# Will this change to a Trainium2 kernel pass its check?

The kernel runs 3 model parts in a row (f5, fnetb, gmlpl) on the 8 cores of one Trainium2 chip. It is written with Tile and Bass and kept as a source tree under src/, which a build step joins into one file. The check builds it, runs it in the instruction-level simulator with the race detector on, and compares the outputs with a reference. The source before the change passes.

## The change

~~~diff
--- a/src/common/consts.py
+++ b/src/common/consts.py
@@ -6,7 +6,7 @@
     Slot("c.zero", (128, 512), BF16, "start", "end"),
     Slot("c.turn", (128, 128), BF16, "start", "f5.qkv"),
     Slot("c.eps", (128, 2), F32, "start", "end"),
-    Slot("c.half", (2, 128), BF16, "start", "fb.down0"),
+    Slot("c.half", (2, 128), BF16, "start", "fb.mix1"),
     Slot("c.avg", (128, 128), F32, "start", "end"),
     Slot("c.dif", (128, 128), F32, "start", "end"),
 ]
--- a/src/common/pe.py
+++ b/src/common/pe.py
@@ -4,6 +4,9 @@
     for i, (lhs, rhs) in enumerate(pairs):
         done = k.nc.tensor.matmul(out, lhsT=lhs, rhs=rhs, start=start and i == 0, stop=stop and i == last)
     return done
+def seed(k, out, rows):
+    for i, x in enumerate(rows):
+        k.nc.tensor.matmul(out, lhsT=k["c.idb"][:], rhs=x, start=i == 0, stop=False)
 def transpose(k, out, in_):
     n = in_.shape[0]
     return k.nc.tensor.transpose(out, in_, k["c.idb"][:n, :n])
--- a/src/f5/hand.py
+++ b/src/f5/hand.py
@@ -1,10 +1,11 @@
 def store_next(k):
     k.exchange.store([(k.outs[0].rearrange("(j p) c -> p j c", p=128)[:, 2:6, 0:768], k["fb.x0"][:])])
-def send(k):
-    y, side, low = k["f5.y"], k["f5.side"], k["f5.low"]
-    parts = [(lambda r, j=j: side[16 * r : 16 * r + 16, j, :], y[16 * j : 16 * j + 16, 768:1024]) for j in range(4)]
-    parts += [(lambda r, j=j: low[16 * r : 16 * r + 16, j, :], y[64 + 16 * j : 80 + 16 * j, :]) for j in range(2)]
-    k.exchange.to_root([side[:], low[:]], parts)
+def send_side(k):
+    y, side = k["f5.y"], k["f5.side"]
+    k.exchange.to_root([side[:]], [(lambda r, j=j: side[16 * r : 16 * r + 16, j, :], y[16 * j : 16 * j + 16, 768:1024]) for j in range(4)])
+def send_low(k):
+    y, low = k["f5.y"], k["f5.low"]
+    k.exchange.to_root([low[:]], [(lambda r, j=j: low[16 * r : 16 * r + 16, j, :], y[64 + 16 * j : 80 + 16 * j, :]) for j in range(2)])
 def store(k):
     out = k.outs[0].rearrange("(j p) c -> p j c", p=128)
     k.exchange.store([(out[:, 2:6, 768:1024], k["f5.side"][:]), (out[:, 0:2, :], k["f5.low"][:])])
--- a/src/fnetb/ffn.py
+++ b/src/fnetb/ffn.py
@@ -1,6 +1,6 @@
 from src.common import bias
-from src.common.ctx import ACT, ALU
-from src.common.pe import accumulate, transpose
+from src.common.ctx import ACT
+from src.common.pe import accumulate, seed, transpose
 from src.fnetb.config import HALF, KD, KH, OWN, W_DOWN, W_UP
 CUTS = ((0, 8), (8, KH))
 def enter(k):
@@ -19,11 +19,11 @@
 def bend(k, hid, bank, cut):
     src = bank[:, 0, : OWN * (cut[1] - cut[0])].rearrange("p (m t) -> p m t", t=OWN)
     return k.tables.activate(hid[:, slice(*cut), :], src, ACT.Gelu_apprx_tanh)
-def down(k, n, hid, bank, tiles, last=KH - 1):
+def down(k, n, hid, bank, tiles, ours=False):
     for t in tiles:
         for h in range(2):
             done = k.nc.tensor.matmul(
-                bank[64 * h : 64 * h + 64, 0, :HALF], lhsT=hid[:, t, :], rhs=W_DOWN[n].view(k, t, HALF * h, HALF), start=t == 0, stop=t == last
+                bank[64 * h : 64 * h + 64, 0, :HALF], lhsT=hid[:, t, :], rhs=W_DOWN[n].view(k, t, HALF * h, HALF), start=t == 0 and not ours, stop=t == KH - 1 and not ours
             )
     return done
 def theirs(k, n):
@@ -40,7 +40,7 @@
             last = down(k, n, k["fb.hidU"], total, range(*cut))
         pipe.mark("pe", last)
     return total
-def run(k, n):
+def run(k, n, residual):
     for i, cut in enumerate(CUTS):
         bank = k.arena.bank("fb.hid", i)
         up(k, n, k["fb.x1T"], bank, cut)
@@ -50,7 +50,8 @@
         copy(out=give[:, cut], in_=total[:, 0, cut])
     k.exchange.to_partner([(k["fb.take"][:], give[:])])
     ours = k.arena.bank("fb.ours")
-    down(k, n, k["fb.hidT"], ours, range(KH), last=None)
+    seed(k, ours[:, 0, :HALF], [x[:] for x in residual])
+    down(k, n, k["fb.hidT"], ours, range(KH), ours=True)
     nc.tensor.matmul(ours[:, 0, :HALF], lhsT=k["c.idb"][:], rhs=k["fb.take"][:], start=False, stop=True)
-    nc.vector.tensor_tensor(out=k["fb.z"][:], in0=ours[:, 0, :HALF], in1=k["fb.res"][:], op=ALU.add)
+    return ours[:, 0, :HALF]
 
--- a/src/fnetb/hand.py
+++ b/src/fnetb/hand.py
@@ -5,7 +5,7 @@
         cut = slice(384 * h, 384 * h + 384)
         k.exchange.gather([(k["fb.x0"][:, :, cut], y[0:64, cut], BY_TOKEN)], i=16)
     for h in range(2):
-        k.nc.vector.tensor_copy(out=k["fb.own"][64 * h : 64 * h + 64, :], in_=y[0:64, 384 * h : 384 * h + 384])
+        k.nc.vector.tensor_copy(out=k["fb.first"][64 * h : 64 * h + 64, :], in_=y[0:64, 384 * h : 384 * h + 384])
 def again(k):
     for h in range(2):
         out = k["fb.x1"][:, :, 384 * h : 384 * h + 384]
--- a/src/fnetb/mix.py
+++ b/src/fnetb/mix.py
@@ -1,5 +1,4 @@
-from src.common.ctx import ALU
-from src.common.pe import accumulate, transpose
+from src.common.pe import accumulate, seed, transpose
 from src.fnetb.config import HALF, KD, W_COS, W_SIN
 def prepare(k):
     ps = k.arena.bank("fb.cst")[:, 0, :].rearrange("p (j c) -> p j c", c=128)
@@ -19,13 +18,15 @@
         for h in range(2):
             k.nc.tensor.matmul(
                 ps[64 * h : 64 * h + 64, :], lhsT=k["fb.ab"][:, c, 64 * s : 64 * s + 64], rhs=w.view(k, c, HALF * h, HALF),
-                start=c + s == 0, stop=c == KD - 1 and s == 1,
+                start=False, stop=c == KD - 1 and s == 1,
             )
-def run(k, n):
+def begin(k, own):
+    ps = k.arena.bank("fb.channels")[:, 0, :HALF]
+    seed(k, ps, [x[:] for x in own])
+    return ps
+def run(k, n, ps):
     for c in range(KD):
         tokens(k, n, c)
-    ps = k.arena.bank("fb.channels")[:, 0, :HALF]
     for c in range(KD):
         channels(k, ps, c)
-    return k.nc.vector.tensor_tensor(out=k["fb.z"][:], in0=ps, in1=k["fb.own"][:], op=ALU.add)
 
--- a/src/fnetb/norm.py
+++ b/src/fnetb/norm.py
@@ -1,26 +1,28 @@
 from src.common.ctx import ACT, ALU
 from src.common.norm import moments
 from src.common.pe import warm
-def run(k, name, out16, out32=None, shift=None):
-    nc, z, st = k.nc, k["fb.z"], k["fb.stat"]
-    moments(k, st[:, 6:8], st[:, 0:6].unsqueeze(1), [z[:]])
+def run(k, name, z, out16, out32=None, shift=None):
+    nc, st = k.nc, k["fb.stat"]
+    moments(k, st[:, 6:8], st[:, 0:6].unsqueeze(1), [z])
     ps = k.arena.bank("fb.moments")[:, 0, :]
     nc.tensor.matmul(ps[:, 0:2], lhsT=k["c.avg"][:], rhs=st[:, 6:8], start=True, stop=True)
     nc.tensor.matmul(ps[:, 2:3], lhsT=k["c.dif"][:], rhs=st[:, 6:7], start=True, stop=True)
     warm(k, 1.1, "fb.warm2")
-    nc.vector.tensor_copy(out=st[:, 9:11], in_=ps[:, 1:3])
-    nc.vector.scalar_tensor_tensor(
-        out=st[:, 11:12], in0=st[:, 10:11], scalar=st[:, 10:11], in1=st[:, 9:10], op0=ALU.mult, op1=ALU.add
-    )
-    k.tables.activate(st[:, 12:13], st[:, 11:12], ACT.Sqrt, bias=k["c.eps"][:, 0:1])
+    nc.scalar.activation(out=st[:, 11:12], in_=ps[:, 2:3], func=ACT.Square)
+    nc.vector.tensor_scalar(out=st[:, 10:11], in0=ps[:, 1:2], scalar1=k["c.eps"][:, 0:1], scalar2=None, op0=ALU.add)
+    k.tables.activate(st[:, 12:13], st[:, 11:12], ACT.Sqrt, bias=st[:, 10:11])
     if name[0] == "a":
         k.tables.swap(ACT.Gelu_apprx_tanh)
     xg = k["fb.xg"]
-    nc.vector.scalar_tensor_tensor(
-        out=xg[:], in0=z[:], scalar=ps[:, 0:1], in1=k[f"fb.g_{name}"][:], op0=ALU.subtract, op1=ALU.mult
-    )
+    nc.vector.scalar_tensor_tensor(out=xg[:], in0=z, scalar=ps[:, 0:1], in1=k[f"fb.g_{name}"][:], op0=ALU.subtract, op1=ALU.mult)
     nc.vector.reciprocal(out=st[:, 12:13], in_=st[:, 12:13])
     for out, add in ((out16, k[f"fb.b_{name}"][:]), (out32, shift)):
         if out is not None:
             nc.vector.scalar_tensor_tensor(out=out, in0=xg[:], scalar=st[:, 12:13], in1=add, op0=ALU.mult, op1=ALU.add)
+def split(k, name, x, high=None):
+    if high is None:
+        high = k[f"{name}h"]
+        k.nc.scalar.copy(out=high[:], in_=x[:])
+    k.nc.vector.tensor_tensor(out=k[f"{name}l"][:], in0=x[:], in1=high[:], op=ALU.subtract)
+    return high, k[f"{name}l"]
 
--- a/src/fnetb/plan.py
+++ b/src/fnetb/plan.py
@@ -5,16 +5,19 @@
     *W_SIN.slots("f5.attend", "fb.mix1"),
     Slot("fb.ct", (128, 512), BF16, "f5.attend", "f5.hand"),
     Slot("fb.cst", (128, 4, 128), BF16, "f5.down", "fb.mix1"),
-    Slot("fb.vec", (2, 10, HALF), BF16, "f5.attend", "fb.down0"),
+    Slot("fb.vec", (2, 10, HALF), BF16, "f5.attend", "fb.mix1"),
     *[Slot(f"fb.{v}_{n}", (128, HALF), BF16, "f5.proj", "fb.down1") for v in "gb" for n in NORMS],
     *W_UP[0].slots("f5.attend", "fb.up0"),
-    *W_DOWN[0].slots("f5.attend", "fb.down0", "f5.proj", (2, 3, 4, 5)),
-    *W_UP[1].slots("f5.proj", "fb.up1", "f5.up", (2,)),
+    *W_DOWN[0].slots("f5.proj", "fb.down0"),
+    *W_UP[1].slots("f5.proj", "fb.up1", "fb.mix0", (2,)),
     *W_DOWN[1].slots("fb.mix0", "fb.down1", "fb.mix1", (4, 5)),
     *[Slot(f"fb.x{n}", (128, 4, 768), BF16, first, last) for n, first, last in ((0, "f5.attend", "g.out"), (1, "f5.hand", "fb.mix1"))],
-    Slot("fb.own", (128, HALF), F32, "f5.hand", "fb.mix1"),
+    Slot("fb.first", (128, HALF), BF16, "f5.hand", "fb.mix0"),
+    Slot("fb.own", (128, HALF), F32, "fb.down0", "fb.mix1"),
+    Slot("fb.ownl", (128, HALF), BF16, "fb.down0", "fb.mix1"),
+    Slot("fb.resh", (128, HALF), BF16, "fb.mix0", "fb.down1"),
+    Slot("fb.resl", (128, HALF), BF16, "fb.mix0", "fb.down1"),
     Slot("fb.ab", (128, KD, 128), BF16, "fb.mix0", "fb.mix1"),
-    Slot("fb.z", (128, HALF), F32, "fb.mix0", "fb.down1"),
     Slot("fb.stat", (128, 16), F32, "fb.mix0", "fb.down1"),
     Slot("fb.xg", (128, HALF), F32, "fb.mix0", "fb.down1"),
     Slot("fb.xa", (128, HALF), BF16, "fb.mix0", "fb.down1"),
--- a/src/gmlpl/inner.py
+++ b/src/gmlpl/inner.py
@@ -57,17 +57,18 @@
         nc.vector.scalar_tensor_tensor(out=at, in0=k["g.total"][:], scalar=st[:, j, MEAN : MEAN + 1], in1=ps, op0=ALU.mult, op1=ALU.subtract)
         nc.vector.scalar_tensor_tensor(out=at, in0=at, scalar=st[:, j, NEG : NEG + 1], in1=k["g.rest"][:], op0=ALU.mult, op1=ALU.add)
         k.tables.activate(at, at, ACT.Gelu_apprx_tanh)
+    k.tables.swap(ACT.Sqrt)
     for j in range(2):
         nc.vector.bn_stats(out=k["g.bn"][:, j, :], in_=v[:, j, :])
     k.exchange.gather([(k["g.bns"][:], k["g.bn"][:], "R p j s -> S p j R s")])
-def other_half(k):
+def other_norm(k):
     nc, st = k.nc, k["g.stat"]
     for j in range(2):
         center(k, k["g.xn"][:, j, :], k["g.x"][:, j, :], st[:, j, MEAN : MEAN + 1], st[:, j, RS : RS + 1])
     flip(k, k["g.xn"], k["g.hT"], [nc.scalar.copy, nc.vector.tensor_copy, nc.scalar.copy])
+def other_half(k):
     for m in range(KC):
         ps = k.arena.bank("g.u", m)[:, 0, :256]
         accumulate(k, ps, [(k["g.wuf"][:, t, 128 * m : 128 * m + 128], k["g.hT"][:, t, :]) for t in range(KX)])
         k.tables.activate(k["g.uT"][:, m, :], ps, ACT.Gelu_apprx_tanh, bias=k["g.bu"][:, m : m + 1])
-    k.tables.swap(ACT.Sqrt)
 
--- a/src/gmlpl/outer.py
+++ b/src/gmlpl/outer.py
@@ -1,17 +1,18 @@
 import concourse.bass as bass
 from src.common import bias
-from src.common.ctx import ALU
+from src.common.ctx import ACT, ALU
 from src.common.norm import center, rstd
-from src.common.pe import accumulate, warm
+from src.common.pe import accumulate
 from src.gmlpl.config import KC, W_OUT, column
-def gate(k):
+def stats(k):
     nc, st = k.nc, k["g.stat"]
     for j in range(2):
         nc.vector.bn_aggr(out=st[:, j, 0:2], in_=k["g.bns"][:, j, :, :])
-    rstd(k, st[:, :, 2:3], st[:, :, 1:2], k["c.eps"][:, 1:2])
+    rstd(k, st[:, :, 2:3], st[:, :, 1:2], k["c.eps"][:, 1:2], ACT.Gelu_apprx_tanh)
     for j in range(2):
         center(k, k["g.vn"][:, j, :], k["g.v"][:, j, :], st[:, j, 0:1], st[:, j, 2:3])
-    warm(k, 1.2, "g.warm3")
+def gate(k):
+    nc = k.nc
     for m in range(KC):
         ps = k.arena.bank("g.side", m)[:, 0, :256]
         accumulate(k, ps, [(k["g.vn"][:, j, 128 * m : 128 * m + 128], k["g.wpT"][:, j, :]) for j in range(2)])
--- a/src/gmlpl/plan.py
+++ b/src/gmlpl/plan.py
@@ -1,16 +1,16 @@
 from src.common.arena import BF16, F32, Banks, Slot
 from src.gmlpl.config import CH, KC, KD, KX, N_ROWS, W_OUT, W_U, W_V
 SLOTS = [
-    *W_U.slots("fb.mix1", "fb.down1"),
-    *W_V.slots("fb.down0", "fb.mix1"),
+    *W_U.slots("fb.up1", "fb.down1"),
+    *W_V.slots("fb.mix0", "fb.mix1"),
     *W_OUT.slots("fb.down1", "g.out"),
-    Slot("g.rows", (32, 128), BF16, "f5.attend", "f5.hand"),
-    Slot("g.cols", (128, N_ROWS), F32, "f5.hand", "g.out"),
-    Slot("g.wp", (128, 2, 256), BF16, "f5.attend", "f5.hand"),
-    Slot("g.wpT", (128, 2, 256), BF16, "f5.hand", "g.out"),
-    Slot("g.ones", (128, 128), BF16, "f5.hand", "fb.mix1"),
-    Slot("g.pos", (128, 256), F32, "f5.hand", "f5.hand"),
-    Slot("g.add", (128, KC, 256), F32, "f5.hand", "g.out"),
+    Slot("g.rows", (32, 128), BF16, "f5.attend", "fb.mix1"),
+    Slot("g.cols", (128, N_ROWS), F32, "fb.mix1", "g.out"),
+    Slot("g.wp", (128, 2, 256), BF16, "f5.attend", "fb.mix1"),
+    Slot("g.wpT", (128, 2, 256), BF16, "fb.mix1", "g.out"),
+    Slot("g.ones", (128, 128), BF16, "fb.mix1", "fb.mix1"),
+    Slot("g.pos", (128, 256), F32, "fb.mix1", "fb.mix1"),
+    Slot("g.add", (128, KC, 256), F32, "fb.mix1", "g.out"),
     Slot("g.x", (128, 2, 768), BF16, "fb.down0", "g.out"),
     Slot("g.x8", (128, 2, 1024), BF16, "g.in", "g.out"),
     Slot("g.stat", (128, 2, 32), F32, "g.in", "g.out"),
@@ -39,14 +39,12 @@
 BANKS = {
     "g.wpT": Banks((6,), 1, BF16),
     "g.cols": Banks((7,)),
-    "g.add": Banks((0, 6)),
+    "g.add": Banks((0, 7)),
     "g.xT": Banks((0, 1, 2), 1, BF16),
     "g.warm": Banks((5,)),
     "g.rows": Banks((5, 6)),
     "g.v": Banks((3, 4)),
     "g.u": Banks((5, 6, 7)),
-    "g.warm2": Banks((4,)),
-    "g.warm3": Banks((7,)),
     "g.side": Banks((0, 1, 2)),
     "g.part": Banks((3, 4, 5, 6)),
     "g.sum": Banks((7,)),
--- a/src/schedule.py
+++ b/src/schedule.py
@@ -18,7 +18,7 @@
 ORDER += [f"fb.{stage}{n}" for n in range(2) for stage in ("mix", "up", "down")] + ["g.in", "g.out", "end"]
 SLOTS = consts.SLOTS + bias.SLOTS + stream.SLOTS + plan.SLOTS + fb_plan.SLOTS + g_plan.SLOTS
 BANKS = plan.BANKS | fb_plan.BANKS | g_plan.BANKS
-TAIL = ("fb.y1T", "fb.take", "g.x", "g.bns", "fb.out", "g.parts", "g.out")
+TAIL = ("fb.y1T", "f5.low", "fb.take", "g.x", "g.bns", "fb.out", "g.parts", "g.out")
 ENGINES = {getattr(mybir.EngineType, name) for name in ("PE", "Activation", "DVE", "Pool", "SP")}
 def run(k):
     with k.tc.sbuf_pool(name="arena", bufs=1) as sbuf, k.tc.psum_pool(name="banks", bufs=1) as psum:
@@ -45,11 +45,10 @@
     g_load.small(k)
     fb_load.fourier(k)
     fb_load.up(k, 0)
-    fb_load.down(k, 0, (0, 1))
     attend.run(k)
     k.stream.pause(k.exchange.last)
-    fb_load.down(k, 0, (2, 3, 4, 5))
-    fb_load.up(k, 1, (0, 1))
+    fb_load.down(k, 0)
+    fb_load.up(k, 1, (0,))
     k.exchange.ready(*(k[name][:] for name in ("f5.g2T", "f5.take", "fb.x0")), sends=5)
     position.mask(k)
     proj.gate(k, 0)
@@ -57,51 +56,58 @@
     proj.run(k)
     ffn.run(k)
     k.stream.pause(arrived=k["f5.g2T"][0:1, 0, 0:1])
-    fb_load.up(k, 1, (2,))
+    fb_load.up(k, 1, (1,))
     fb_hand.enter(k)
     k.stream.pause(arrived=k["fb.x0"][0:1, 0, 0:1])
-    k.exchange.ready(*(k[name][:] for name in ("fb.y1T", "fb.take", "f5.side", "f5.low", "fb.x1")), sends=5)
+    k.exchange.ready(*(k[name][:] for name in ("fb.y1T", "f5.side", "fb.take", "fb.x1")), sends=5)
     fb_mix.prepare(k)
-    fb_load.spread(k, 1)
-    position.prepare(k)
-    position.added(k)
+    warm(k, 3.2, "fb.warm")
 def fnetb(k):
+    own = [k["fb.first"]]
     for n in range(2):
-        fb_mix.run(k, n)
+        z = fb_mix.begin(k, own)
+        fb_mix.run(k, n, z)
         if n == 0:
-            fb_load.down(k, 1, (0, 1, 2, 3))
-            hand.store_next(k)
+            fb_load.up(k, 1, (2,))
+            fb_load.down(k, 1, (0, 1))
+            g_load.half(k, "v")
         else:
             fb_load.down(k, 1, (4, 5))
-            g_load.half(k, "u")
-        fb_norm.run(k, f"a{n}", k["fb.xa"][:], k["fb.res"][:], k["fb.bb"][:, n, :])
+            hand.store_next(k)
+        fb_norm.run(k, f"a{n}", z, k["fb.xa"][:], k["fb.res"][:], k["fb.bb"][:, n, :])
         fb_ffn.enter(k)
-        fb_ffn.run(k, n)
-        k.stream.pause(arrived=k["fb.take"][0:1, 0:1])
+        residual = fb_norm.split(k, "fb.res", k["fb.res"])
+        hand.send_low(k) if n else hand.send_side(k)
+        k.stream.pause(arrived=k["fb.y1T"][0:1, 0, 0:1])
+        g_load.half(k, "u") if n else fb_load.down(k, 1, (2, 3))
+        z = fb_ffn.run(k, n, residual)
         if n == 0:
-            g_load.half(k, "v")
-            hand.send(k)
-            fb_norm.run(k, "b0", k["fb.x2"][:], k["fb.own"][:], k["fb.b_b0"][:])
+            fb_norm.run(k, "b0", z, k["fb.x2"][:], k["fb.own"][:], k["fb.b_b0"][:])
             fb_hand.again(k)
+            own = fb_norm.split(k, "fb.own", k["fb.own"], k["fb.x2"])
             k.stream.pause(arrived=k["fb.x1"][0:1, 0, 0:1])
-            k.exchange.ready(*(k[name][:] for name in TAIL), sends=8)
+            k.exchange.ready(*(k[name][:] for name in TAIL), sends=9)
+            position.prepare(k)
+            fb_load.spread(k, 1)
             inner.prepare_v(k)
-            warm(k, 1.5, "fb.warm")
+            position.added(k)
         else:
-            hand.store(k)
-            fb_norm.run(k, "b1", k["fb.x2"][:])
+            fb_norm.run(k, "b1", z, k["fb.x2"][:])
             fb_hand.leave(k)
             k.stream.pause(arrived=k["g.x"][0:1, 0, 0:1])
             g_load.out(k)
             inner.prepare_u(k)
-            warm(k, 1.5, "g.warm")
+            warm(k, 2.0, "g.warm")
 def gmlpl(k):
     inner.gate_half(k)
     fb_hand.send(k)
     k.stream.pause(arrived=k["g.bns"][0:1, 0, 0, 0:1].bitcast(BF16))
     fb_hand.store(k)
+    hand.store(k)
+    inner.other_norm(k)
+    outer.residual(k)
+    outer.stats(k)
     inner.other_half(k)
-    outer.residual(k)
     outer.gate(k)
     outer.project(k)
     outer.finish(k)
~~~

## Review

The change moves slot lifetimes, splits one send to the root into send_side and send_low, and reorders fnetb and gmlpl. What does src/schedule.py fix for order, stages, readiness counts and streams before the change?

~~~text
$ cat -n src/schedule.py | sed -n '1,80p'
1	from concourse import mybir
2	from src.common import bias, consts, pipeline, stream
3	from src.common.arena import BF16, Arena, BankRing
4	from src.common.exchange import Exchange
5	from src.common.pe import warm
6	from src.common.tables import Tables
7	from src.f5 import attend, ffn, front, hand, load, plan, proj, qkv
8	from src.fnetb import ffn as fb_ffn
9	from src.fnetb import hand as fb_hand
10	from src.fnetb import load as fb_load
11	from src.fnetb import mix as fb_mix
12	from src.fnetb import norm as fb_norm
13	from src.fnetb import plan as fb_plan
14	from src.gmlpl import inner, outer, position
15	from src.gmlpl import load as g_load
16	from src.gmlpl import plan as g_plan
17	ORDER = ["start", "f5.front", "f5.qkv", "f5.attend", "f5.proj", "f5.up", "f5.down", "f5.hand"]
18	ORDER += [f"fb.{stage}{n}" for n in range(2) for stage in ("mix", "up", "down")] + ["g.in", "g.out", "end"]
19	SLOTS = consts.SLOTS + bias.SLOTS + stream.SLOTS + plan.SLOTS + fb_plan.SLOTS + g_plan.SLOTS
20	BANKS = plan.BANKS | fb_plan.BANKS | g_plan.BANKS
21	TAIL = ("fb.y1T", "fb.take", "g.x", "g.bns", "fb.out", "g.parts", "g.out")
22	ENGINES = {getattr(mybir.EngineType, name) for name in ("PE", "Activation", "DVE", "Pool", "SP")}
23	def run(k):
24	    with k.tc.sbuf_pool(name="arena", bufs=1) as sbuf, k.tc.psum_pool(name="banks", bufs=1) as psum:
25	        k.arena = Arena(sbuf, psum, SLOTS, BANKS, ORDER)
26	        k.exchange, k.stream, k.tables, k.pipe = Exchange(k.tc), stream.Stream(k), Tables(k), pipeline.Pipeline(k)
27	        with k.tc.manual_schedule(engines=ENGINES):
28	            f5(k)
29	            fnetb(k)
30	            gmlpl(k)
31	def f5(k):
32	    consts.identity(k)
33	    load.first(k)
34	    k.exchange.ready(k["f5.modrows"][:])
35	    bias.clear(k)
36	    front.run(k)
37	    load.second(k)
38	    qkv.run(k, BankRing(k.arena, "f5.ring"))
39	    load.biases(k)
40	    load.small(k)
41	    fb_load.biases(k)
42	    g_load.biases(k)
43	    fb_load.rows(k)
44	    fb_load.vectors(k)
45	    g_load.small(k)
46	    fb_load.fourier(k)
47	    fb_load.up(k, 0)
48	    fb_load.down(k, 0, (0, 1))
49	    attend.run(k)
50	    k.stream.pause(k.exchange.last)
51	    fb_load.down(k, 0, (2, 3, 4, 5))
52	    fb_load.up(k, 1, (0, 1))
53	    k.exchange.ready(*(k[name][:] for name in ("f5.g2T", "f5.take", "fb.x0")), sends=5)
54	    position.mask(k)
55	    proj.gate(k, 0)
56	    fb_load.spread(k, 0)
57	    proj.run(k)
58	    ffn.run(k)
59	    k.stream.pause(arrived=k["f5.g2T"][0:1, 0, 0:1])
60	    fb_load.up(k, 1, (2,))
61	    fb_hand.enter(k)
62	    k.stream.pause(arrived=k["fb.x0"][0:1, 0, 0:1])
63	    k.exchange.ready(*(k[name][:] for name in ("fb.y1T", "fb.take", "f5.side", "f5.low", "fb.x1")), sends=5)
64	    fb_mix.prepare(k)
65	    fb_load.spread(k, 1)
66	    position.prepare(k)
67	    position.added(k)
68	def fnetb(k):
69	    for n in range(2):
70	        fb_mix.run(k, n)
71	        if n == 0:
72	            fb_load.down(k, 1, (0, 1, 2, 3))
73	            hand.store_next(k)
74	        else:
75	            fb_load.down(k, 1, (4, 5))
76	            g_load.half(k, "u")
77	        fb_norm.run(k, f"a{n}", k["fb.xa"][:], k["fb.res"][:], k["fb.bb"][:, n, :])
78	        fb_ffn.enter(k)
79	        fb_ffn.run(k, n)
80	        k.stream.pause(arrived=k["fb.take"][0:1, 0:1])
~~~

The result fixed the order of stages and the readiness lists: the changed list after the fb.x0 pause drops f5.low, and TAIL gains f5.low with sends=9. How does src/common/exchange.py count sends, announce readiness and make a sender wait?

~~~text
$ cat -n src/common/exchange.py | sed -n '1,80p'
1	import concourse.bass as bass
2	from concourse import mybir
3	from concourse.replica_groups import CoreAddress, get_dma_mask_from_physical, logical_to_physical_core_id
4	from src.common.ctx import CORES
5	from src.common.order import until
6	ALL = [list(range(CORES))]
7	ROOT = 0
8	def rank_of(arm):
9	    return arm.logical % CORES
10	def route(arm, rank):
11	    target = logical_to_physical_core_id(arm.logical - rank_of(arm) + rank, arm.node_id_4)
12	    at = CoreAddress.from_physical(target)
13	    return dict(pid=at.pnc, routing_id=at.rid, dma_engine_mask=get_dma_mask_from_physical(arm.pa.phys, target))
14	class Exchange:
15	    def __init__(self, tc):
16	        self.tc, self.block, self.cc, self.sent, self.last = tc, None, None, 0, None
17	    def ready(self, *outs, sends=1):
18	        self.block = self.tc.collective(replica_groups=ALL, shared_outs=list(outs), sems=sends)
19	        self.cc, self.sent = self.block.__enter__(), 0
20	    def _send(self, parts, how, sizes, behind=None):
21	        got, inc = self.cc.sems[self.sent], 0
22	        for out, mine, pattern in parts:
23	            inc += self.cc.remote_dma_broadcast_einops(out, mine, remote_sem=got, sizes=sizes, **{how: pattern})
24	            if behind is not None:
25	                until(self, self.cc.last_trigger.ins, behind)
26	        self.last = self.cc.last_trigger
27	        self.cc.wait_inc(got, inc, acquire=[out for out, _, _ in parts])
28	        self._next()
29	    def _next(self):
30	        self.sent += 1
31	        if self.sent == len(self.cc.sems):
32	            self.block.__exit__(None, None, None)
33	    def gather(self, parts, behind=None, **sizes):
34	        self._send(parts, "repeat", sizes, behind)
35	    def arms(self, *engines):
36	        for arm in self.tc.SwitchCoreId([getattr(mybir.EngineType, e) for e in engines], n=128):
37	            yield arm, rank_of(arm)
38	    def to_partner(self, parts):
39	        got = self.cc.sems[self.sent]
40	        for arm, rank in self.arms("Pool"):
41	            how = route(arm, rank ^ 1)
42	            assert how["dma_engine_mask"] == 0xFFFF
43	            to = dict(rid=how["routing_id"], pnc=how["pid"], write_sem=got.sem)
44	            pieces = [([bass.Src(mine)], [bass.Dst(out, **to)]) for out, mine in parts]
45	            self.cc.remote_dma_fused([bass.RemoteDMATransfer(dma_engine_mask=0xFFFF, pieces=pieces)])
46	        self.cc.wait_inc(got, 16, acquire=[out for out, _ in parts])
47	        self._next()
48	    def to_root(self, outs, parts, own=True):
49	        got = self.cc.sems[self.sent]
50	        for arm, rank in self.arms("Pool"):
51	            how = route(arm, ROOT)
52	            if own or rank != ROOT:
53	                to = dict(rid=how["routing_id"], pnc=how["pid"], write_sem=got.sem)
54	                pieces = [([bass.Src(mine)], [bass.Dst(view(rank), **to)]) for view, mine in parts]
55	                self.cc.remote_dma_fused([bass.RemoteDMATransfer(dma_engine_mask=how["dma_engine_mask"], pieces=pieces)])
56	            if rank == ROOT:
57	                base, node = arm.logical - rank, arm.node_id_4
58	                cores = [logical_to_physical_core_id(base + r, node) for r in range(CORES) if own or r != ROOT]
59	                self.cc.wait_inc(got, sum(get_dma_mask_from_physical(c, arm.pa.phys).bit_count() for c in cores), acquire=list(outs))
60	        self._next()
61	    def store(self, parts):
62	        for _, rank in self.arms("SP"):
63	            for out, in_ in parts if rank == ROOT else ():
64	                self.tc.nc.sync.dma_start(out=out, in_=in_)
65	    def scatter(self, parts, **sizes):
66	        self._send(parts, "rearrange", sizes)
~~~

The change also moves slot lifetimes. How does src/common/arena.py place slots and banks, and who may share bytes?

~~~text
$ cat -n src/common/arena.py | sed -n '1,80p'
1	import random
2	from dataclasses import dataclass
3	from concourse import mybir
4	F32, BF16 = mybir.dt.float32, mybir.dt.bfloat16
5	SBUF_BYTES = 206 * 1024
6	BANK_BYTES = 2048
7	WIDTH = {F32: 4, BF16: 2}
8	@dataclass(frozen=True)
9	class Slot:
10	    name: str
11	    shape: tuple
12	    dtype: object
13	    first: str
14	    last: str
15	    @property
16	    def nbytes(self):
17	        size = WIDTH[self.dtype]
18	        for n in self.shape[1:]:
19	            size *= n
20	        return -(-size // 32) * 32
21	def pack(slots, index):
22	    at, done = {}, []
23	    for s in slots:
24	        lo, hi = index[s.first], index[s.last]
25	        spot = 0
26	        for a, b in sorted((a, b) for a, b, i, j in done if i <= hi and lo <= j):
27	            if spot + s.nbytes <= a:
28	                break
29	            spot = max(spot, b)
30	        if spot + s.nbytes > SBUF_BYTES:
31	            return None
32	        at[s.name] = spot
33	        done.append((spot, spot + s.nbytes, lo, hi))
34	    return at
35	def place(slots, order):
36	    index = {stage: i for i, stage in enumerate(order)}
37	    for i, stage in enumerate(order):
38	        live = sum(s.nbytes for s in slots if index[s.first] <= i <= index[s.last])
39	        assert live <= SBUF_BYTES, f"{stage} needs {live} bytes of {SBUF_BYTES}"
40	    for seed in range(400):
41	        noise = random.Random(seed)
42	        span = {s.name: (index[s.last] - index[s.first] + 1) * (1 + (noise.random() if seed else 0)) for s in slots}
43	        at = pack(sorted(slots, key=lambda s: (-span[s.name], -s.nbytes)), index)
44	        if at:
45	            return at
46	    raise AssertionError("no packing found: shorten the life of some slots")
47	@dataclass(frozen=True)
48	class Banks:
49	    firsts: tuple
50	    count: int = 1
51	    dtype: object = F32
52	class Arena:
53	    def __init__(self, sbuf, psum, slots, banks, order):
54	        self.sbuf, self.psum, self.banks = sbuf, psum, banks
55	        self.slots = {s.name: s for s in slots}
56	        assert len(self.slots) == len(slots), "two slots have the same name"
57	        self.at = place(slots, order)
58	        self.live = {}
59	    def __getitem__(self, name):
60	        if name not in self.live:
61	            s, flat = self.slots[name], name.replace(".", "_")
62	            self.live[name] = self.sbuf.tile(list(s.shape), s.dtype, name=flat, tag=flat, offset=self.at[name])
63	        return self.live[name]
64	    def bank(self, use, i=0):
65	        b = self.banks[use]
66	        first = b.firsts[i % len(b.firsts)]
67	        name = f"bank{first}_{b.count}_{'f' if b.dtype == F32 else 'h'}"
68	        shape = [128, b.count, BANK_BYTES // WIDTH[b.dtype]]
69	        return self.psum.tile(shape, b.dtype, name=name, tag=name, offset=first * BANK_BYTES)
70	class BankRing:
71	    def __init__(self, arena, use):
72	        self.arena, self.use, self.turn = arena, use, 0
73	    def next(self):
74	        self.turn += 1
75	        return self.arena.bank(self.use, self.turn - 1)
~~~

exchange.py lines 17-32 give each send its own semaphore and close the block when the sends are used up; arena.py lines 59-63 create a slot's tile at its first access, at the offset that line 57 placed by stage lifetimes. Which sends does src/fnetb/hand.py make, so that the counts 5 and 9 can be checked?

~~~text
$ cat -n src/fnetb/hand.py | sed -n '1,60p'
1	BY_TOKEN = "R (j i) c -> S (R i) j c"
2	def enter(k):
3	    y = k["f5.y"]
4	    for h in range(2):
5	        cut = slice(384 * h, 384 * h + 384)
6	        k.exchange.gather([(k["fb.x0"][:, :, cut], y[0:64, cut], BY_TOKEN)], i=16)
7	    for h in range(2):
8	        k.nc.vector.tensor_copy(out=k["fb.own"][64 * h : 64 * h + 64, :], in_=y[0:64, 384 * h : 384 * h + 384])
9	def again(k):
10	    for h in range(2):
11	        out = k["fb.x1"][:, :, 384 * h : 384 * h + 384]
12	        k.exchange.gather([(out, k["fb.x2"][64 * h : 64 * h + 64, :], BY_TOKEN)], i=16)
13	def leave(k):
14	    x2 = k["fb.x2"]
15	    k.exchange.gather([(k["g.x"][:, :, 384 * h : 384 * h + 384], x2[64 * h + 32 : 64 * h + 64, :], BY_TOKEN) for h in range(2)], i=16)
16	def send(k):
17	    out, x2 = k["fb.out"], k["fb.x2"]
18	    parts = [
19	        (lambda r, j=j, h=h: out[16 * r : 16 * r + 16, j, 384 * h : 384 * h + 384], x2[64 * h + 16 * j : 64 * h + 16 * j + 16, :])
20	        for h in range(2) for j in range(2)
21	    ]
22	    k.exchange.to_root([out[:]], parts)
23	def store(k):
24	    out = k.outs[1].rearrange("(j p) c -> p j c", p=128)
25	    k.exchange.store([(out[:, 2:4, :], k["g.x"][:]), (out[:, 0:2, :], k["fb.out"][:])])
~~~

The earlier lines left open how the tail consumes its sends. In what order do lines 80 to 120 of src/schedule.py run the stages before the change?

~~~text
$ cat -n src/schedule.py | sed -n '80,120p'
80	        k.stream.pause(arrived=k["fb.take"][0:1, 0:1])
81	        if n == 0:
82	            g_load.half(k, "v")
83	            hand.send(k)
84	            fb_norm.run(k, "b0", k["fb.x2"][:], k["fb.own"][:], k["fb.b_b0"][:])
85	            fb_hand.again(k)
86	            k.stream.pause(arrived=k["fb.x1"][0:1, 0, 0:1])
87	            k.exchange.ready(*(k[name][:] for name in TAIL), sends=8)
88	            inner.prepare_v(k)
89	            warm(k, 1.5, "fb.warm")
90	        else:
91	            hand.store(k)
92	            fb_norm.run(k, "b1", k["fb.x2"][:])
93	            fb_hand.leave(k)
94	            k.stream.pause(arrived=k["g.x"][0:1, 0, 0:1])
95	            g_load.out(k)
96	            inner.prepare_u(k)
97	            warm(k, 1.5, "g.warm")
98	def gmlpl(k):
99	    inner.gate_half(k)
100	    fb_hand.send(k)
101	    k.stream.pause(arrived=k["g.bns"][0:1, 0, 0, 0:1].bitcast(BF16))
102	    fb_hand.store(k)
103	    inner.other_half(k)
104	    outer.residual(k)
105	    outer.gate(k)
106	    outer.project(k)
107	    outer.finish(k)
~~~

The change alters down, run and the final addition in src/fnetb/ffn.py. Which sends does the file make?

~~~text
$ cat -n src/fnetb/ffn.py | sed -n '1,60p'
1	from src.common import bias
2	from src.common.ctx import ACT, ALU
3	from src.common.pe import accumulate, transpose
4	from src.fnetb.config import HALF, KD, KH, OWN, W_DOWN, W_UP
5	CUTS = ((0, 8), (8, KH))
6	def enter(k):
7	    tr = k.arena.bank("fb.x1T")[:, 0, :].rearrange("p (k t) -> p k t", t=128)
8	    for c in range(3):
9	        transpose(k, tr[:, c, :], k["fb.xa"][:, 128 * c : 128 * c + 128])
10	    out = k["fb.x1T"][:].rearrange("p (h c) t -> p h c t", h=2)
11	    k.nc.vector.tensor_copy(out=out, in_=tr[:, :3, :].rearrange("p c (h t) -> p h c t", h=2))
12	    k.exchange.to_partner([(k["fb.y1T"][:], k["fb.x1T"][:])])
13	def up(k, n, x, bank, cut):
14	    for m in range(*cut):
15	        out = bank[:, 0, OWN * (m - cut[0]) : OWN * (m - cut[0]) + OWN]
16	        pairs = [(W_UP[n].view(k, t, 128 * m, 128), x[:, t, :]) for t in range(KD)]
17	        last = accumulate(k, out, [bias.column(k, f"fb.up{n}", OWN, 128 * m)] + pairs)
18	    return last
19	def bend(k, hid, bank, cut):
20	    src = bank[:, 0, : OWN * (cut[1] - cut[0])].rearrange("p (m t) -> p m t", t=OWN)
21	    return k.tables.activate(hid[:, slice(*cut), :], src, ACT.Gelu_apprx_tanh)
22	def down(k, n, hid, bank, tiles, last=KH - 1):
23	    for t in tiles:
24	        for h in range(2):
25	            done = k.nc.tensor.matmul(
26	                bank[64 * h : 64 * h + 64, 0, :HALF], lhsT=hid[:, t, :], rhs=W_DOWN[n].view(k, t, HALF * h, HALF), start=t == 0, stop=t == last
27	            )
28	    return done
29	def theirs(k, n):
30	    pipe, banks, total = k.pipe, [k.arena.bank("fb.hid", 2 + i) for i in range(2)], k.arena.bank("fb.theirs")
31	    tiles = [k["fb.y1T"], k["fb.hidU"], k["c.idb"], k["c.bias"], *W_UP[n].tiles_of(k), *W_DOWN[n].tiles_of(k), *banks, total]
32	    with pipe.section(tiles):
33	        ready = []
34	        for bank, cut in zip(banks, CUTS):
35	            pipe.wait("act", pipe.mark("pe", up(k, n, k["fb.y1T"], bank, cut)))
36	            ready.append(pipe.mark("act", bend(k, k["fb.hidU"], bank, cut)))
37	        k.tables.swap(ACT.Sqrt)
38	        for mark, cut in zip(ready, CUTS):
39	            pipe.wait("pe", mark)
40	            last = down(k, n, k["fb.hidU"], total, range(*cut))
41	        pipe.mark("pe", last)
42	    return total
43	def run(k, n):
44	    for i, cut in enumerate(CUTS):
45	        bank = k.arena.bank("fb.hid", i)
46	        up(k, n, k["fb.x1T"], bank, cut)
47	        bend(k, k["fb.hidT"], bank, cut)
48	    total, give, nc = theirs(k, n), k["fb.give"], k.nc
49	    for copy, cut in ((nc.scalar.copy, slice(0, 160)), (nc.vector.tensor_copy, slice(160, HALF))):
50	        copy(out=give[:, cut], in_=total[:, 0, cut])
51	    k.exchange.to_partner([(k["fb.take"][:], give[:])])
52	    ours = k.arena.bank("fb.ours")
53	    down(k, n, k["fb.hidT"], ours, range(KH), last=None)
54	    nc.tensor.matmul(ours[:, 0, :HALF], lhsT=k["c.idb"][:], rhs=k["fb.take"][:], start=False, stop=True)
55	    nc.vector.tensor_tensor(out=k["fb.z"][:], in0=ours[:, 0, :HALF], in1=k["fb.res"][:], op=ALU.add)
~~~

The change calls position.added after inner.prepare_v, and residual and stats before other_half. Which tiles does src/gmlpl/inner.py read, and which send does it make?

~~~text
$ cat -n src/gmlpl/inner.py | sed -n '1,75p'
1	from src.common import bias
2	from src.common.ctx import ACT, ALU
3	from src.common.norm import center, moments
4	from src.common.pe import accumulate, transpose
5	from src.gmlpl.config import CH, KC, KD, KX, W_U, W_V, column
6	MEAN, VAR, RS, NEG = 24, 25, 26, 27
7	def fold(k, w, out):
8	    vector, extra = k.nc.vector, k["g.extra"]
9	    for t in range(KX):
10	        if t + KX < KD:
11	            vector.tensor_scalar_mul(extra[:], w.view(k, t + KX, 0, CH), column(k, "g_a0", t + KX))
12	            vector.scalar_tensor_tensor(
13	                out=out[:, t, :], in0=w.view(k, t, 0, CH), scalar=column(k, "g_a0", t), in1=extra[:], op0=ALU.mult, op1=ALU.add
14	            )
15	        else:
16	            vector.tensor_scalar_mul(out[:, t, :], w.view(k, t, 0, CH), column(k, "g_a0", t))
17	def prepare_v(k):
18	    nc, shift = k.nc, k["g.shift"]
19	    fold(k, W_V, k["g.wvf"])
20	    nc.vector.tensor_copy(out=shift[:], in_=k["g.cols"][:, 8:16])
21	    total, rest = (k.arena.bank("g.rows", i)[:, 0, :CH] for i in range(2))
22	    accumulate(k, rest, [(shift[:, t : t + 1].broadcast_to([128, 128]), W_V.view(k, t, 0, CH)) for t in range(KD)] + [bias.pair(k, "g.v", 128, 0, CH)])
23	    nc.scalar.copy(out=k["g.rest"][:], in_=rest)
24	    accumulate(k, total, [(k["g.ones"][:], k["g.wvf"][:, t, :]) for t in range(KX)])
25	    nc.scalar.copy(out=k["g.total"][:], in_=total)
26	def prepare_u(k):
27	    fold(k, W_U, k["g.wuf"])
28	    ps = k.arena.bank("g.cols")[:, 0, :KC]
29	    for m in range(KC):
30	        accumulate(k, ps[:, m : m + 1], [(W_U.view(k, t, 128 * m, 128), k["g.shift"][:, t : t + 1]) for t in range(KD)])
31	    k.nc.vector.tensor_tensor(out=k["g.bu"][:], in0=ps, in1=k["g.cols"][:, 22 : 22 + KC], op=ALU.add)
32	def flip(k, x, out, evacuate):
33	    for b in range(KX // 2):
34	        ps = k.arena.bank("g.xT", b)[:, 0, :].rearrange("p (c t) -> p c t", t=256)
35	        for c in range(2):
36	            for j in range(2):
37	                transpose(k, ps[:, c, 128 * j : 128 * j + 128], x[:, j, 256 * b + 128 * c : 256 * b + 128 * c + 128])
38	        evacuate[b](out=out[:, 2 * b : 2 * b + 2, :], in_=ps[:, :2, :])
39	def stats(k):
40	    st, x = k["g.stat"], k["g.x"]
41	    for j in range(2):
42	        raw = st[:, j, 0:18].rearrange("p (c s) -> p c s", s=6)
43	        moments(k, st[:, j, MEAN : VAR + 1], raw, [x[:, j, 0:512], x[:, j, 512:768], x[:, j, 0:256]])
44	    k.tables.activate(st[:, :, RS : RS + 1], st[:, :, VAR : VAR + 1], ACT.Sqrt, bias=k["c.eps"][:, 1:2])
45	    k.tables.swap(ACT.Gelu_apprx_tanh)
46	    k.nc.vector.reciprocal(out=st[:, :, RS : RS + 1], in_=st[:, :, RS : RS + 1])
47	    k.nc.vector.tensor_scalar_mul(st[:, :, NEG : NEG + 1], st[:, :, RS : RS + 1], -1.0)
48	def gate_half(k):
49	    nc, v, st = k.nc, k["g.v"], k["g.stat"]
50	    flip(k, k["g.x"], k["g.xT"], [nc.scalar.copy] * 3)
51	    sums = [k.arena.bank("g.v", j)[:, 0, :CH] for j in range(2)]
52	    for j, ps in enumerate(sums):
53	        accumulate(k, ps, [(k["g.xT"][:, t, 128 * j : 128 * j + 128], k["g.wvf"][:, t, :]) for t in range(KX)])
54	    stats(k)
55	    for j, ps in enumerate(sums):
56	        at = v[:, j, :]
57	        nc.vector.scalar_tensor_tensor(out=at, in0=k["g.total"][:], scalar=st[:, j, MEAN : MEAN + 1], in1=ps, op0=ALU.mult, op1=ALU.subtract)
58	        nc.vector.scalar_tensor_tensor(out=at, in0=at, scalar=st[:, j, NEG : NEG + 1], in1=k["g.rest"][:], op0=ALU.mult, op1=ALU.add)
59	        k.tables.activate(at, at, ACT.Gelu_apprx_tanh)
60	    for j in range(2):
61	        nc.vector.bn_stats(out=k["g.bn"][:, j, :], in_=v[:, j, :])
62	    k.exchange.gather([(k["g.bns"][:], k["g.bn"][:], "R p j s -> S p j R s")])
63	def other_half(k):
64	    nc, st = k.nc, k["g.stat"]
65	    for j in range(2):
66	        center(k, k["g.xn"][:, j, :], k["g.x"][:, j, :], st[:, j, MEAN : MEAN + 1], st[:, j, RS : RS + 1])
67	    flip(k, k["g.xn"], k["g.hT"], [nc.scalar.copy, nc.vector.tensor_copy, nc.scalar.copy])
68	    for m in range(KC):
69	        ps = k.arena.bank("g.u", m)[:, 0, :256]
70	        accumulate(k, ps, [(k["g.wuf"][:, t, 128 * m : 128 * m + 128], k["g.hT"][:, t, :]) for t in range(KX)])
71	        k.tables.activate(k["g.uT"][:, m, :], ps, ACT.Gelu_apprx_tanh, bias=k["g.bu"][:, m : m + 1])
72	    k.tables.swap(ACT.Sqrt)
~~~

The counts still need the sends of the last stages. Which sends does src/gmlpl/outer.py make?

~~~text
$ cat -n src/gmlpl/outer.py | sed -n '1,70p'
1	import concourse.bass as bass
2	from src.common import bias
3	from src.common.ctx import ALU
4	from src.common.norm import center, rstd
5	from src.common.pe import accumulate, warm
6	from src.gmlpl.config import KC, W_OUT, column
7	def gate(k):
8	    nc, st = k.nc, k["g.stat"]
9	    for j in range(2):
10	        nc.vector.bn_aggr(out=st[:, j, 0:2], in_=k["g.bns"][:, j, :, :])
11	    rstd(k, st[:, :, 2:3], st[:, :, 1:2], k["c.eps"][:, 1:2])
12	    for j in range(2):
13	        center(k, k["g.vn"][:, j, :], k["g.v"][:, j, :], st[:, j, 0:1], st[:, j, 2:3])
14	    warm(k, 1.2, "g.warm3")
15	    for m in range(KC):
16	        ps = k.arena.bank("g.side", m)[:, 0, :256]
17	        accumulate(k, ps, [(k["g.vn"][:, j, 128 * m : 128 * m + 128], k["g.wpT"][:, j, :]) for j in range(2)])
18	        nc.vector.scalar_tensor_tensor(
19	            out=k["g.side"][:, m, :], in0=ps, scalar=column(k, "g_s0", m), in1=k["g.add"][:, m, :], op0=ALU.mult, op1=ALU.add
20	        )
21	        nc.vector.tensor_tensor(out=k["g.gated"][:, m, :], in0=k["g.side"][:, m, :], in1=k["g.uT"][:, m, :], op=ALU.mult)
22	def project(k):
23	    nc, part, banks = k.nc, k["g.part"], [k.arena.bank("g.part", i)[:, 0, :] for i in range(4)]
24	    for m in range(KC):
25	        for i, ps in enumerate(banks):
26	            j, n = divmod(i, 2)
27	            lhs, rhs = k["g.gated"][:, m, 128 * j : 128 * j + 128], W_OUT.view(k, m, 512 * n, 512)
28	            nc.tensor.matmul(ps, lhsT=lhs, rhs=rhs, start=m == 0, stop=m == KC - 1)
29	    for i, ps in enumerate(banks):
30	        j, n = divmod(i, 2)
31	        copy = nc.vector.tensor_copy if n else nc.scalar.copy
32	        copy(out=part[:, j, 512 * n : 512 * n + 512], in_=ps)
33	        if n:
34	            k.exchange.scatter([(k["g.parts"][:, :, j, :], part[:, j, :], "R p (S c) -> S p R c")])
35	def residual(k):
36	    nc, x, x8 = k.nc, k["g.x"], k["g.x8"]
37	    nc.gpsimd.tensor_copy(out=x8[:, :, 0:768], in_=x[:])
38	    nc.gpsimd.tensor_copy(out=x8[:, :, 768:1024], in_=x[:, :, 0:256])
39	    nc.gpsimd.tensor_copy(out=k["g.res"][:], in_=x8[:, :, bass.ds(k.pid["pool"] * 128, 128)])
40	def finish(k):
41	    ps = k.arena.bank("g.sum")[:, 0, :256]
42	    accumulate(k, ps, [bias.pair(k, "g.out", 128, 0, 256)] + [(k["c.idb"][:], k["g.parts"][:, r, :, :]) for r in range(8)])
43	    out = k["g.out"]
44	    k.nc.vector.tensor_tensor(out=out[:, :, 0:128], in0=ps.rearrange("p (j c) -> p j c", j=2), in1=k["g.res"][:], op=ALU.add)
45	    parts = [(lambda rank, j=j: out[:, j, 128 * rank : 128 * rank + 128], out[:, j, 0:128]) for j in range(2)]
46	    k.exchange.to_root([out[:]], parts, own=False)
47	    k.exchange.store([(k.outs[2].rearrange("(j p) c -> p j c", p=128), out[:])])
~~~

The move of position leaves another question: which slots and banks does src/gmlpl/position.py use and in which order?

~~~text
$ cat -n src/gmlpl/position.py | sed -n '1,50p'
1	from src.common import bias
2	from src.common.ctx import ALU
3	from src.common.pe import accumulate, transpose
4	from src.common.rows import columns
5	from src.gmlpl.config import KC, N_ROWS, column
6	def mask(k):
7	    wp = k["g.wp"]
8	    k.nc.gpsimd.affine_select(
9	        out=wp[:], in_=wp[:], compare_op=ALU.is_ge, fill=0.0, base=0, pattern=[[128, 2], [-1, 256]], channel_multiplier=1
10	    )
11	def prepare(k):
12	    nc, wp, wpT = k.nc, k["g.wp"], k["g.wpT"]
13	    columns(k, k["g.cols"], k["g.rows"], N_ROWS, "g.cols")
14	    ps = k.arena.bank("g.wpT")[:, 0, :512].rearrange("p (s t) -> p s t", s=2)
15	    for t in range(2):
16	        for s in range(2):
17	            transpose(k, ps[:, s, 128 * t : 128 * t + 128], wp[:, t, 128 * s : 128 * s + 128])
18	    nc.vector.tensor_copy(out=wpT[:], in_=ps)
19	def added(k):
20	    nc, rows, pos = k.nc, k.arena.bank("g.add", 0)[:, 0, :256], k.arena.bank("g.add", 1)[:, 0, :256]
21	    nc.vector.memset(k["g.ones"][:], 1.0)
22	    accumulate(k, rows, [(k["g.ones"][:], k["g.wpT"][:, s, :]) for s in range(2)])
23	    accumulate(k, pos, [bias.pair(k, "g.pos", 128, 0, 256)])
24	    nc.scalar.copy(out=k["g.pos"][:], in_=pos)
25	    for m in range(KC):
26	        nc.vector.scalar_tensor_tensor(
27	            out=k["g.add"][:, m, :], in0=rows, scalar=column(k, "b_s0", m), in1=k["g.pos"][:], op0=ALU.mult, op1=ALU.add
28	        )
~~~

position.py line 21 sets g.ones in added, now placed after prepare_v, whose line 24 reads it. Is g.ones written elsewhere in src/?

~~~text
$ grep -rnE 'g\.ones|position\.(added|prepare)|ACT\.Square' src
src/gmlpl/inner.py:24:    accumulate(k, total, [(k["g.ones"][:], k["g.wvf"][:, t, :]) for t in range(KX)])
src/gmlpl/plan.py:11:    Slot("g.ones", (128, 128), BF16, "f5.hand", "fb.mix1"),
src/gmlpl/position.py:21:    nc.vector.memset(k["g.ones"][:], 1.0)
src/gmlpl/position.py:22:    accumulate(k, rows, [(k["g.ones"][:], k["g.wpT"][:, s, :]) for s in range(2)])
src/schedule.py:66:    position.prepare(k)
src/schedule.py:67:    position.added(k)
~~~

The grep showed position.py line 21 as the only writer of g.ones in src/. No line read says whether the build or the simulator reports the read first. Does the check stop at the read of g.ones in prepare_v?

## Verdict

1. Before, schedule.py lines 66-67 ran position.prepare and position.added ahead of fnetb; line 88 ran inner.prepare_v later. The change calls position.prepare, spread, prepare_v, then position.added.
2. The grep over src/ shows one write of g.ones, the memset at position.py line 21, inside added. inner.py line 24 reads g.ones as lhsT inside prepare_v. That read now precedes the memset in program order, and the tile is created by the read. Bytes are unwritten or those of an earlier tile. This read likely fires.
3. Send counts close. Group one: y1T, side, take, two gathers, 5. TAIL: y1T, low, take, g.x, g.bns, fb.out, two scatters, g.out, 9.
4. Step 2 weighs most. No line read shows which check reports it; a read of unwritten SBUF is likely.

Forecast: bad read.

## The check

~~~text
tile_stack_f5_fnetb_gmlpl.py: 40 modules, 1539 lines
E   concourse.bass_interp.WorkerFailure: Worker process crashed during simulation: 1 (exit code 1), 2 (exit code 1), 3 (exit code 1), 4 (exit code 1), 5 (exit code 1), 6 (exit code 1), 7 (exit code 1), 8 (exit code 1)
E   Worker 1 raised RuntimeError: Attempt to read data for sbuf tensor g_ones_2746 (id: 161) accessed memory that's potentially conflicting with
E     - fb_wdown0_5_1046 (debug: Some(OpDebugInfo(OpDebugInfoData { op_name: None, tensorizer_id: None, filename: Some("tile_stack_f5_fnetb_gmlpl.py"), lineno: Some(92), bass_funcname: Some("common_arena__Arena.__getitem__"), kernel_name: Some("test_tile_stack_f5_fnetb_gmlpl:timed_kernel"), 
E    [len(self.mem_ids) = 187]
E   caused by RuntimeError: in instruction I-5460: OpDebugInfo(OpDebugInfoData { op_name: None, tensorizer_id: None, filename: Some("tile_stack_f5_fnetb_gmlpl.py"), lineno: Some(183), bass_funcname: Some("common_pe__accumulate"), kernel_name: Some("test_tile_stack_f5_fnetb_gmlpl:timed_kernel"), 
E   (The other workers' errors are in this exception's `raised`, and on stderr.)
1 failed
~~~

## Finding the cause

The output names g_ones read over bytes last written by fb_wdown0_5, raised in accumulate of common_pe, which matches inner.py line 24 before the memset. What is the order of the lines around prepare_v in the changed src/schedule.py?

~~~text
$ cat -n src/schedule.py | sed -n '66,115p'
66	    own = [k["fb.first"]]
67	    for n in range(2):
68	        z = fb_mix.begin(k, own)
69	        fb_mix.run(k, n, z)
70	        if n == 0:
71	            fb_load.up(k, 1, (2,))
72	            fb_load.down(k, 1, (0, 1))
73	            g_load.half(k, "v")
74	        else:
75	            fb_load.down(k, 1, (4, 5))
76	            hand.store_next(k)
77	        fb_norm.run(k, f"a{n}", z, k["fb.xa"][:], k["fb.res"][:], k["fb.bb"][:, n, :])
78	        fb_ffn.enter(k)
79	        residual = fb_norm.split(k, "fb.res", k["fb.res"])
80	        hand.send_low(k) if n else hand.send_side(k)
81	        k.stream.pause(arrived=k["fb.y1T"][0:1, 0, 0:1])
82	        g_load.half(k, "u") if n else fb_load.down(k, 1, (2, 3))
83	        z = fb_ffn.run(k, n, residual)
84	        if n == 0:
85	            fb_norm.run(k, "b0", z, k["fb.x2"][:], k["fb.own"][:], k["fb.b_b0"][:])
86	            fb_hand.again(k)
87	            own = fb_norm.split(k, "fb.own", k["fb.own"], k["fb.x2"])
88	            k.stream.pause(arrived=k["fb.x1"][0:1, 0, 0:1])
89	            k.exchange.ready(*(k[name][:] for name in TAIL), sends=9)
90	            position.prepare(k)
91	            fb_load.spread(k, 1)
92	            inner.prepare_v(k)
93	            position.added(k)
94	        else:
95	            fb_norm.run(k, "b1", z, k["fb.x2"][:])
96	            fb_hand.leave(k)
97	            k.stream.pause(arrived=k["g.x"][0:1, 0, 0:1])
98	            g_load.out(k)
99	            inner.prepare_u(k)
100	            warm(k, 2.0, "g.warm")
101	def gmlpl(k):
102	    inner.gate_half(k)
103	    fb_hand.send(k)
104	    k.stream.pause(arrived=k["g.bns"][0:1, 0, 0, 0:1].bitcast(BF16))
105	    fb_hand.store(k)
106	    hand.store(k)
107	    inner.other_norm(k)
108	    outer.residual(k)
109	    outer.stats(k)
110	    inner.other_half(k)
111	    outer.gate(k)
112	    outer.project(k)
113	    outer.finish(k)
~~~

The lines showed prepare_v at line 92 and position.added at line 93 of the changed src/schedule.py. Does placing added ahead of prepare_v give g.ones its bytes before the read, and does the rest of the change pass?

The message says that a read of g_ones met bytes last written through fb_wdown0_5, a weight tile that the plan ends at fb.down0, inside accumulate. src/gmlpl/inner.py line 24, in prepare_v, reads g.ones as lhsT to sum g.wvf. The one writer of g.ones in src/ is the memset at line 21 of src/gmlpl/position.py, inside added. The change moved the position work behind fb_hand.again and put position.added(k) at line 93 of src/schedule.py, after inner.prepare_v(k) at line 92; before, added ran in f5. The matmul therefore comes first in program order, no write of g.ones stands ahead of it to wait for, and the bytes still belong to the old weight.

~~~diff
--- a/src/schedule.py
+++ b/src/schedule.py
@@ -89,8 +89,8 @@
             k.exchange.ready(*(k[name][:] for name in TAIL), sends=9)
             position.prepare(k)
             fb_load.spread(k, 1)
+            position.added(k)
             inner.prepare_v(k)
-            position.added(k)
         else:
             fb_norm.run(k, "b1", z, k["fb.x2"][:])
             fb_hand.leave(k)
~~~

The memset of g.ones now precedes the matmuls that read it, and the position work stays in the gap after the second gather. The read error on g_ones should go away and the check likely passes; Square's table is the point left unproven.

~~~text
tile_stack_f5_fnetb_gmlpl.py: 40 modules, 1539 lines
Relative error of output 0 in the simulator: 2.510e-03
Relative error of output 1 in the simulator: 4.025e-03
Relative error of output 2 in the simulator: 5.648e-03
1 passed
~~~

The fix was run again with one part left out at a time (lines of the changed kernel):
- src/schedule.py:92: needed; without it: E   AssertionError: Releasing unallocated Tile BassTileRelease(name='I-4761', opcode='TileRelease', engine=EngineType.SP, debug=OpDebugInfo(op_name=None, tensorizer_id=None, filename='
- src/schedule.py:93: not needed, the check passes without it.

What is left of the fix, which passes:

~~~diff
--- a/src/schedule.py
+++ b/src/schedule.py
@@ -89,6 +89,7 @@
             k.exchange.ready(*(k[name][:] for name in TAIL), sends=9)
             position.prepare(k)
             fb_load.spread(k, 1)
+            position.added(k)
             inner.prepare_v(k)
             position.added(k)
         else:
~~~

## Why

The change calls position.added in src/schedule.py after inner.prepare_v. The memset at src/gmlpl/position.py line 21, inside added, is the one write of g.ones in src/, and src/gmlpl/inner.py line 24, inside prepare_v, reads that tile, so the read came first. The run stopped at a read of g_ones, potentially conflicting with fb_wdown0_5. With added ahead of prepare_v the check passed, and it also passed with added called both before and after. The runs moved or repeated added as a whole, so they do not isolate its memset. With no call of added, the check failed with another message, about releasing an unallocated tile.

In these runs the kernel passed where a call of added stood before prepare_v, and failed where its only call stood after it.

Read before the verdict: src/schedule.py:1-80, src/common/exchange.py:1-80, src/common/arena.py:1-80, src/fnetb/hand.py:1-60, src/schedule.py:80-120, src/fnetb/ffn.py:1-60, src/gmlpl/inner.py:1-75, src/gmlpl/outer.py:1-70, src/gmlpl/position.py:1-50.
